# Will this change to a Trainium2 kernel pass its check?

The kernel runs 3 model parts in a row (whispd, granmoe, helium) on the 8 cores of one Trainium2 chip. It is written with Tile and Bass and kept as a source tree under src/, which a build step joins into one file. The check builds it, runs it in the instruction-level simulator with the race detector on, and compares the outputs with a reference. The source before the change passes.

## The change

~~~diff
--- a/src/schedule.py
+++ b/src/schedule.py
@@ -24,9 +24,10 @@
         yield from vectors.loads(k, group)
     yield from gloads.gates(k)
     yield from hloads.trig(k)
-    yield from gloads.loads(k, "g0 u0 [mix2] d0 g1 u1 d1 g2 u2 [low] d2 g3 u3 d3")
+    yield from gloads.loads(k, "g0 u0 [mix2] d0 g1 u1 d1 [low] g2 u2 d2 g3 u3 d3")
     yield from hloads.past(k, "k")
     yield from hloads.weights(k, "qkv")
+    yield Gate("tokens")
     yield from hloads.past(k, "v")
     yield from hloads.weights(k, "o")
 def setup(k):
@@ -85,7 +86,7 @@
         x.gather("mix2", k["mix2"][:], "R p a t -> S p R a t")
     k.vec.widen(hconfig.VECTORS[0], 4)
     rope.finish(k, 7)
-    warm.run(k, 28, 3)
+    warm.run(k, 24, 3)
 def feed_forward(k):
     with opened(k, k["rx3"][:]) as x:
         k.stage("w_out2")
--- a/src/whispd/loads.py
+++ b/src/whispd/loads.py
@@ -13,7 +13,7 @@
 def loads(k):
     w = {n: k.ins[f"whispd_w_{n}"] for n in ("q", "k", "v", "o", "ck", "cv")}
     x, mem = k.ins["whispd_x"], rows(k.ins["whispd_mem"])
-    inward, qk, _ = VECTORS
+    inward, qk, later = VECTORS
     yield Load("x2", x[:2 * LOW, :].rearrange("(i t) d -> t i d", i=2), slice(0, LOW))
     yield Load("x2", x[2 * LOW:, :].rearrange("(i t) d -> t i d", i=2), slice(LOW, HALF))
     yield from vectors.loads(k, inward)
@@ -31,8 +31,8 @@
     yield row(k, "cv")
     for part, src in zip("AB", heads(w["o"])):
         yield Load(f"wo{part}", src)
+    yield from vectors.loads(k, later)
 def second(k):
-    yield from vectors.loads(k, VECTORS[2])
     yield Load("wcq", rows(k.ins["whispd_w_cq"]))
     yield row(k, "co")
     for part, src in zip("AB", heads(k.ins["whispd_w_co"])):
~~~

## Review

The diff moves the marker [low], adds Gate("tokens") and shortens a warm run in src/schedule.py, and moves the later vector loads in src/whispd/loads.py. This read of lines 1 to 80 asks in what order the loads are issued and where the markers and gates are defined or consumed.

~~~text
$ cat -n src/schedule.py | sed -n '1,80p'
1	from concourse.mybir import EngineType
2	from src.common import consts, ids, norms, stream, vectors, warm
3	from src.common.background import Background
4	from src.common.dt import ACT
5	from src.common.exchange import opened
6	from src.common.stream import Gate
7	from src.granmoe import config as gconfig, enter as genter, experts, loads as gloads, plan as gplan, result as gresult, select
8	from src.helium import attn, config as hconfig, enter as henter, loads as hloads, out as hout, past, plan as hplan, qkv as hqkv, rope
9	from src.whispd import config as wconfig, cross_attn, enter, ffn, loads as wloads, masks, memory, plan, qkv, result, self_attn
10	from src.whispd.config import LOW
11	from src.whispd.out_proj import Out
12	STAGES = ["w_in", "w_qkv", "w_self", "w_mix1", "w_out1", "w_cq", "w_cross", "w_mix2", "w_out2", "w_up", "w_down", "w_sum",
13	          "g_in", "g_exp", "g_mix", "h_in", "h_qkv", "h_attn", "h_mix", "h_out", "end"]
14	GROUPS = [*wconfig.VECTORS, *hconfig.VECTORS]
15	SHARDS = {**wconfig.SHARDS, **gconfig.SHARDS, **hconfig.SHARDS}
16	def bufs():
17	    small = [*consts.bufs("w_in", "end"), *ids.bufs("w_in", "end"), *vectors.bufs(GROUPS, "w_in", "h_in")]
18	    return [*small, *plan.BUFS, *gplan.BUFS, *hplan.BUFS]
19	def loads(k):
20	    yield from wloads.loads(k)
21	    yield Gate("keys")
22	    yield from wloads.second(k)
23	    for group in hconfig.VECTORS:
24	        yield from vectors.loads(k, group)
25	    yield from gloads.gates(k)
26	    yield from hloads.trig(k)
27	    yield from gloads.loads(k, "g0 u0 [mix2] d0 g1 u1 d1 g2 u2 [low] d2 g3 u3 d3")
28	    yield from hloads.past(k, "k")
29	    yield from hloads.weights(k, "qkv")
30	    yield from hloads.past(k, "v")
31	    yield from hloads.weights(k, "o")
32	def setup(k):
33	    k.ids = ids.Ids(k.nc)
34	    k.vec = vectors.Vectors(k, GROUPS)
35	    k.stream = stream.Stream(k, loads(k))
36	    k.stage("w_in")
37	    k.nc.scalar.preload_act_table_set(norms.TABLES)
38	    consts.make(k)
39	    ids.load(k)
40	    k.vec.widen(wconfig.VECTORS[0])
41	def late_setup(k):
42	    g = k.nc.gpsimd
43	    masks.run(k)
44	    qkv.clear_queries(k, "q")
45	    g.memset(k["kB"][64:, :], 0.0)
46	    qkv.set_ones(k, k["v1"])
47	    g.memset(k["pT1"][:, :, 96:], 0.0)
48	    qkv.set_ones(k, k["cv0"])
49	    for m in ("mix1", "mix2"):
50	        g.memset(k[m][64:, 1, :], 0.0)
51	    memory.twice(k)
52	def self_attention(k, bg):
53	    with opened(k, k["rx1"][:]) as x:
54	        late_setup(k)
55	        k.stage("w_qkv")
56	        qkv.run(k)
57	        k.stage("w_self")
58	        self_attn.run(k, bg)
59	        k.stage("w_mix1")
60	        x.gather("mix1", k["mix1"][:], "R p a t -> S p R a t")
61	def cross_attention(k, bg, pair, keys, values):
62	    bg.step(6)
63	    pair.to_pair(*keys, memory.ENGINES, 0)
64	    pair.pair_sent("keys", keys[0], memory.ENGINES, 0)
65	    qkv.clear_queries(k, "cq")
66	    k.nc.gpsimd.memset(k["pT2"][:, :, 96:], 0.0)
67	    def fill():
68	        k.vec.widen(wconfig.VECTORS[2], 6)
69	        bg.drain()
70	        pair.to_pair(*values, memory.ENGINES, 1)
71	        pair.pair_sent("values", values[0], memory.ENGINES, 1)
72	    k.stage("w_out1")
73	    out = Out(k, "bo_row")
74	    out.run("rx1", "woA", "woB", enter.own_rows(k), "x_1", "h2", "h2T", "whispd_g_c", "whispd_b_c", fill)
75	    with opened(k, k["rx2"][:]) as x:
76	        k.stage("w_cq")
77	        ffn.constants(k)
78	        cross_attn.queries(k)
79	        k.stage("w_cross")
80	        rope.prepare(k)
~~~

Lines 19 to 31 show the loads order: wloads.loads, Gate keys, second, helium vectors, gates, trig, granmoe weights, past k, helium qkv weights, past v, helium o weights. The Gate class comes from src/common/stream.py by the import at line 6. How does the stream treat a Gate, a bracketed name and a tile slot, and on which engines does it issue loads?

~~~text
$ cat -n src/common/stream.py | sed -n '1,80p'
1	from typing import NamedTuple
2	from src.common import order
3	RING = 24
4	class Load(NamedTuple):
5	    buf: str
6	    src: object
7	    part: object = slice(None)
8	def pieces(buf, src, width=256):
9	    for at in range(0, src.shape[2], width):
10	        cols = slice(at, at + width)
11	        yield Load(buf, src[:, :, cols], (slice(None), slice(None), cols))
12	class Gate(NamedTuple):
13	    mark: str
14	class Stream:
15	    def __init__(self, k, loads):
16	        self.k, self.loads, self.next, self.count = k, list(loads), 0, 0
17	        self.held = None
18	        self.sems = [k.tc.alloc_semaphore(f"load{i}") for i in range(RING)]
19	    def advance(self):
20	        k = self.k
21	        while self.next < len(self.loads):
22	            one = self.loads[self.next]
23	            if isinstance(one, Gate):
24	                if one.mark not in k.marks:
25	                    return
26	                self.held = k.marks[one.mark]
27	                self.next += 1
28	                continue
29	            if not k.arena.open(one.buf):
30	                return
31	            first = self.next
32	            while self.next < len(self.loads) and getattr(self.loads[self.next], "buf", None) == one.buf:
33	                self.next += 1
34	            self.issue(self.loads[first:self.next])
35	    def issue(self, parts):
36	        k, sem = self.k, self.sems[self.count % RING]
37	        self.count += 1
38	        tile = k[parts[0].buf]
39	        with k.tc.tile_critical(name=f"load_{parts[0].buf}", done={(sem, 16 * len(parts)): [tile[:]]}) as section:
40	            for one in parts:
41	                k.nc.sync.dma_start(out=tile[one.part], in_=one.src).then_inc(sem, 16)
42	        if self.held is not None:
43	            order.after(k, section, self.held, "loads wait for the exchange")
44	            self.held = None
~~~

The previous lines of src/schedule.py stopped at 80, inside cross_attention. What remains of the schedule, from mix2 gather through the warm run of the diff to the end, and where is Gate "tokens" or "low" opened?

~~~text
$ cat -n src/schedule.py | sed -n '80,150p'
80	        rope.prepare(k)
81	        select.run(k)
82	        past.zeros(k)
83	        cross_attn.run(k)
84	        k.stage("w_mix2")
85	        x.gather("mix2", k["mix2"][:], "R p a t -> S p R a t")
86	    k.vec.widen(hconfig.VECTORS[0], 4)
87	    rope.finish(k, 7)
88	    warm.run(k, 28, 3)
89	def feed_forward(k):
90	    with opened(k, k["rx3"][:]) as x:
91	        k.stage("w_out2")
92	        out = Out(k, "bco_row")
93	        gelu = lambda: k.nc.scalar.preload_act_table(ACT.Gelu_apprx_tanh)
94	        down = []
95	        def fill():
96	            down.append(ffn.Down(k, (6, 7)))
97	            warm.run(k, 4, 5)
98	        out.run("rx2", "wcoA", "wcoB", k["x_1"], "x_2", "h3", "h3T", "whispd_g_m", "whispd_b_m", fill, gelu)
99	        k.stage("w_up")
100	        ffn.up(k)
101	        k.nc.scalar.preload_act_table_set(norms.TABLES)
102	        k.stage("w_down")
103	        down[0].run()
104	        k.stage("w_sum")
105	        x.gather("low", k["part"][:].rearrange("p c t -> p (c t)"), "R p n -> S p R n")
106	    with opened(k, k["rx3b"][:], stream="side") as x:
107	        x.gather("high", k["partb"][:].rearrange("p c t -> p (c t)"), "R p n -> S p R n")
108	    warm.run(k, 28, 2)
109	def whispd(k):
110	    bg = Background(memory.units(k))
111	    keys, values = ([part(k, j) for j in range(2)] for part in (memory.key_parts, memory.value_parts))
112	    with opened(k, *keys[1], *values[1], stream="pair", sends=2) as pair:
113	        warm.run(k, 3, 7)
114	        found = enter.stats(k)
115	        k.stream.advance()
116	        enter.run(k, *found)
117	        k.vec.widen(wconfig.VECTORS[1], 4)
118	        pair.meet()
119	    self_attention(k, bg)
120	    cross_attention(k, bg, pair, keys, values)
121	    feed_forward(k)
122	def granmoe(k):
123	    with opened(k, k["rx5"][:]) as x:
124	        k.stage("g_in")
125	        genter.run(k, (6, 7))
126	        k.stage("g_exp")
127	        experts.run(k, lambda: genter.token_norms(k, 4))
128	        k.stage("g_mix")
129	        gresult.tokens(k, hconfig.ROWS, 0)
130	        x.gather("tokens", k["y5"][:].rearrange("p c t -> p (c t)"), "R p n -> S p R n", hold=True)
131	    with opened(k, k["rx6"][:], stream="side") as x:
132	        x.scatter("parts", k["yb"][:], "R (S t) d -> S (R t) d")
133	    k.nc.scalar.preload_act_table_set(norms.TABLES)
134	    result.high(k, 1)
135	    result.rows(k, 2)
136	    genter.own_rows(k, 3)
137	    past.run(k)
138	def helium(k):
139	    k.stage("h_in")
140	    henter.run(k)
141	    henter.token_norms(k)
142	    k.stage("h_qkv")
143	    hqkv.run(k)
144	    with opened(k, k["rx8"][:]) as x:
145	        k.stage("h_attn")
146	        attn.run(k)
147	        k.stage("h_mix")
148	        x.gather("heads", k["hmix"][:], "R p n -> S p R n")
149	    with opened(k, k["rx7"][:], stream="side") as x:
150	        gresult.rows(k, 6)
~~~

stream.py lines 19 to 44 answer the order question: a Gate stops the stream until its mark exists in k.marks, then the next load is ordered after the mark; loads go out on nc.sync over 24 ring semaphores. schedule.py line 130 gathers "tokens" with hold=True. The import at schedule.py line 5 leads to exchange.py: where are marks set, and what does hold defer?

~~~text
$ cat -n src/common/exchange.py | sed -n '1,80p'
1	from contextlib import contextmanager
2	from concourse import bass, mybir
3	from concourse.replica_groups import get_hbm_peer
4	from src.common.dt import GROUP
5	ARRIVED, SENT = range(2)
6	class Exchange:
7	    def __init__(self, k, cc, dsts):
8	        self.k, self.cc, self.dsts = k, cc, dsts
9	    def meet(self):
10	        self.cc.wait_entry_barrier(synchronizes=self.dsts)
11	    def broadcast(self, name, src, hold=False, **pattern):
12	        [dst], sems = self.dsts, self.cc.sems
13	        inc = self.cc.remote_dma_broadcast_einops(dst, src, remote_sem=sems[ARRIVED], local_sem=sems[SENT], **pattern)
14	        own = self.k.nc.gpsimd.remote_dma_broadcast_local_sem_inc
15	        self.k.marks[name] = self.cc.wait_inc(sems[SENT], own, acquire_for_writing=[src], block_collective=True)
16	        self.cc.wait_inc(sems[ARRIVED], inc, acquire=[dst], block_collective=hold)
17	    def gather(self, name, src, pattern, hold=False):
18	        self.broadcast(name, src, hold, repeat=pattern)
19	    def scatter(self, name, src, pattern, hold=False):
20	        self.broadcast(name, src, hold, rearrange=pattern)
21	    def to_pair(self, srcs, dsts, engines, turn):
22	        sems = self.cc.sems[2 * turn:2 * turn + 2]
23	        for arm in self.k.tc.SwitchCoreId([mybir.EngineType.Pool], n=128):
24	            peer = get_hbm_peer(arm.pa)
25	            self.cc.remote_dma_fused([
26	                bass.RemoteDMATransfer(
27	                    dma_engine_mask=mask & peer.peer_dma_mask,
28	                    srcs=[src],
29	                    dsts=[bass.Dst(dst, rid=peer.peer_routing_id, pnc=peer.peer_pid, write_sem=sems[ARRIVED].sem)],
30	                )
31	                for dst, src, mask in zip(dsts, srcs, engines, strict=True)
32	            ], local_sem=sems[SENT])
33	        self.cc.wait_inc(sems[ARRIVED], sum(e.bit_count() for e in engines), acquire=dsts)
34	    def pair_sent(self, name, srcs, engines, turn):
35	        n = sum(e.bit_count() for e in engines)
36	        self.k.marks[name] = self.cc.wait_inc(self.cc.sems[2 * turn + SENT], n, acquire_for_writing=srcs, block_collective=True)
37	@contextmanager
38	def opened(k, *dsts, stream=None, sends=1):
39	    with k.tc.collective(replica_groups=GROUP, shared_outs=list(dsts), sems=2 * sends, stream=stream) as cc:
40	        yield Exchange(k, cc, list(dsts))
~~~

schedule.py line 115 calls stream.advance once, and stream.py line 22 onward needs later calls to pass a Gate. Which lines of src/ call advance, set or read marks, order sections, build Gate objects, or define arena.open and the loads of the three networks?

~~~text
$ grep -rnE 'advance\(|marks|Gate\(|order\.after|def open|def after|hold|def stage|def loads|def past|def weights|def trig' src
src/schedule.py:19:def loads(k):
src/schedule.py:21:    yield Gate("keys")
src/schedule.py:115:        k.stream.advance()
src/schedule.py:130:        x.gather("tokens", k["y5"][:].rearrange("p c t -> p (c t)"), "R p n -> S p R n", hold=True)
src/common/ctx.py:8:        self.marks = {}
src/common/ctx.py:11:    def stage(self, name):
src/common/ctx.py:13:        self.stream.advance()
src/common/arena.py:36:    def open(self, name):
src/common/stream.py:12:class Gate(NamedTuple):
src/common/stream.py:19:    def advance(self):
src/common/stream.py:24:                if one.mark not in k.marks:
src/common/stream.py:26:                self.held = k.marks[one.mark]
src/common/stream.py:43:            order.after(k, section, self.held, "loads wait for the exchange")
src/common/order.py:6:def after(k, one, earlier, reason):
src/common/vectors.py:22:    def staged(self):
src/common/vectors.py:30:def loads(k, group):
src/common/exchange.py:11:    def broadcast(self, name, src, hold=False, **pattern):
src/common/exchange.py:15:        self.k.marks[name] = self.cc.wait_inc(sems[SENT], own, acquire_for_writing=[src], block_collective=True)
src/common/exchange.py:16:        self.cc.wait_inc(sems[ARRIVED], inc, acquire=[dst], block_collective=hold)
src/common/exchange.py:17:    def gather(self, name, src, pattern, hold=False):
src/common/exchange.py:18:        self.broadcast(name, src, hold, repeat=pattern)
src/common/exchange.py:19:    def scatter(self, name, src, pattern, hold=False):
src/common/exchange.py:20:        self.broadcast(name, src, hold, rearrange=pattern)
src/common/exchange.py:36:        self.k.marks[name] = self.cc.wait_inc(self.cc.sems[2 * turn + SENT], n, acquire_for_writing=srcs, block_collective=True)
src/common/exchange.py:38:def opened(k, *dsts, stream=None, sends=1):
src/whispd/cross_attn.py:25:                k.marks.setdefault("keys", mm)
src/whispd/cross_attn.py:31:    def weights(self, h, n):
src/whispd/enter.py:24:        k.marks.setdefault("x", norms.row_stats(k, x[:, i, :], 2, st))
src/whispd/self_attn.py:14:def weights(k, h):
src/whispd/loads.py:13:def loads(k):
src/whispd/loads.py:21:    yield Gate("x")
src/granmoe/loads.py:2:def loads(k, parts):
src/granmoe/loads.py:6:            yield Gate(part[1:-1])
src/helium/loads.py:2:def trig(k):
src/helium/loads.py:5:def past(k, n):
src/helium/loads.py:7:def weights(k, names):
~~~

exchange.py line 15 sets the mark to the sender-side wait, and stage in ctx.py line 13 advances the stream; so Gate "tokens" passes at a stage after schedule.py line 130, and line 139 is one. arena.open at arena.py line 36 came up in that grep. When does the arena let a tile open, and what happens at each stage to those whose life ended?

~~~text
$ cat -n src/common/arena.py | sed -n '1,70p'
1	from typing import NamedTuple
2	from src.common.dt import nbytes
3	LIMIT = 200 * 1024
4	STEP = 64
5	class Buf(NamedTuple):
6	    name: str
7	    shape: tuple
8	    dtype: object
9	    first: str
10	    last: str
11	def lay_out(bufs, stages):
12	    at = {s: i for i, s in enumerate(stages)}
13	    span = {b.name: (at[b.first], at[b.last], -(-nbytes(b.shape, b.dtype) // STEP) * STEP) for b in bufs}
14	    assert len(span) == len(bufs), "two buffers of one name"
15	    placed, offsets = [], {}
16	    for b in sorted(bufs, key=lambda b: (span[b.name][0] - span[b.name][1], -span[b.name][2])):
17	        first, last, size = span[b.name]
18	        assert first <= last, b
19	        busy = sorted((o, o + n) for o, n, f, l in placed if f <= last and first <= l)
20	        o = 0
21	        for lo, hi in busy:
22	            if o + size <= lo:
23	                break
24	            o = max(o, hi)
25	        placed.append((o, size, first, last))
26	        offsets[b.name] = o
27	    top = max(o + n for o, n, _, _ in placed)
28	    assert top <= LIMIT, f"SBUF plan takes {top} of {LIMIT} bytes"
29	    return offsets, top
30	class Arena:
31	    def __init__(self, pool, bufs, stages):
32	        self.pool, self.bufs, self.tiles = pool, {b.name: b for b in bufs}, {}
33	        self.at = {s: i for i, s in enumerate(stages)}
34	        self.now = 0
35	        self.offsets, self.top = lay_out(bufs, stages)
36	    def open(self, name):
37	        return self.at[self.bufs[name].first] <= self.now
38	    def __getitem__(self, name):
39	        b = self.bufs[name]
40	        assert self.at[b.first] <= self.now <= self.at[b.last], f"{name} is used outside its stages ({b.first} to {b.last})"
41	        if name not in self.tiles:
42	            self.tiles[name] = self.pool.tile(list(b.shape), b.dtype, name=name, offset=self.offsets[name])
43	        return self.tiles[name]
~~~

schedule.py line 137 runs past.run before the h_in stage of line 139, while the diff places past "v" behind Gate "tokens". Which tiles do the helium loads open, what life does each plan give its tiles, and who reads them?

~~~text
$ grep -rnE 'Buf\(|"h_|"g_|"w_|def |past|yield|vpast|_v' src/helium
src/helium/config.py:13:SHARDS |= {f"helium_{n}_past": (None, SPLIT8, None, None) for n in "kv"}
src/helium/past.py:3:def zeros(k):
src/helium/past.py:5:def run(k, banks=(4, 5, 6)):
src/helium/past.py:10:            nc.tensor.transpose(t[:, i, :], k["kpast"][:, 8 * j + i, :], k["ident"][:])
src/helium/attn.py:4:def run(k):
src/helium/attn.py:30:        nc.tensor.matmul(mix[:, G * b:G * b + G], k["vpast"][:, b, :], k["hp"][:, G * b:G * b + G], start=False, stop=b == B - 1)
src/helium/rope.py:2:def prepare(k):
src/helium/rope.py:11:def finish(k, bank):
src/helium/rope.py:18:def apply(k, ps, x):
src/helium/plan.py:5:    Buf("hwq", (128, DT, G * E), BF16, "g_in", "h_qkv"),
src/helium/plan.py:6:    Buf("hwk", (128, DT, E), BF16, "g_in", "h_qkv"),
src/helium/plan.py:7:    Buf("hwv", (128, DT, E), BF16, "g_in", "h_qkv"),
src/helium/plan.py:8:    Buf("hwo", (128, DT, OUT), BF16, "g_in", "h_out"),
src/helium/plan.py:9:    Buf("kpast", (PAST, B, E), BF16, "g_in", "g_mix"),
src/helium/plan.py:10:    Buf("vpast", (PAST, B, E), BF16, "g_in", "h_attn"),
src/helium/plan.py:11:    Buf("kT", (E, B, PAST), BF16, "g_mix", "h_attn"),
src/helium/plan.py:12:    Buf("trig", (2, 64), BF16, "w_in", "g_exp"),
src/helium/plan.py:13:    Buf("trig2", (2, 128), BF16, "w_cross", "w_mix2"),
src/helium/plan.py:14:    Buf("trig_col", (128, 2), F32, "w_cross", "w_mix2"),
src/helium/plan.py:15:    Buf("swap", (128, 128), F32, "w_cross", "w_mix2"),
src/helium/plan.py:16:    Buf("turn", (128, 128), F32, "w_mix2", "h_qkv"),
src/helium/plan.py:17:    Buf("ones_f", (128, 128), F32, "w_cross", "h_attn"),
src/helium/plan.py:18:    Buf("hx", (128, UNIQUE, B), BF16, "h_in", "h_out"),
src/helium/plan.py:19:    Buf("hxg", (128, DT, N), BF16, "h_in", "h_qkv"),
src/helium/plan.py:20:    Buf("hsq", (128, UNIQUE, B), BF16, "h_in", "h_in"),
src/helium/plan.py:21:    Buf("hxn", (B, UNIQUE, 128), BF16, "h_in", "h_out"),
src/helium/plan.py:22:    Buf("hrstd", (128, N), F32, "h_in", "h_qkv"),
src/helium/plan.py:23:    Buf("hrow", (N, 1), F32, "h_in", "h_qkv"),
src/helium/plan.py:24:    Buf("hq_f", (E, N), F32, "h_qkv", "h_qkv"),
src/helium/plan.py:25:    Buf("hk_f", (E, N), F32, "h_qkv", "h_qkv"),
src/helium/plan.py:26:    Buf("hq", (E, N), BF16, "h_qkv", "h_attn"),
src/helium/plan.py:27:    Buf("hk", (E, N), BF16, "h_qkv", "h_attn"),
src/helium/plan.py:28:    Buf("hv", (N, E), BF16, "h_qkv", "h_attn"),
src/helium/plan.py:29:    Buf("qmask", (E, 25 * N), BF16, "w_cross", "h_attn"),
src/helium/plan.py:30:    Buf("hprod", (E, N), F32, "h_attn", "h_attn"),
src/helium/plan.py:31:    Buf("hdiag", (N, N), BF16, "h_attn", "h_attn"),
src/helium/plan.py:32:    Buf("hnew", (N, N), BF16, "h_attn", "h_attn"),
src/helium/plan.py:33:    Buf("hp", (PAST, N), BF16, "h_attn", "h_attn"),
src/helium/plan.py:34:    Buf("hinv", (E, N), F32, "h_attn", "h_attn"),
src/helium/plan.py:35:    Buf("hmix", (E, N), BF16, "h_attn", "h_mix"),
(57 lines in all)
~~~

arena.py lines 36 to 43 open a tile from its first stage on. plan.py lines 8 and 10 give hwo until h_out and vpast until h_attn, and attn.py line 30 reads vpast; past.py line 10 reads kpast, which the diff leaves ahead of the gate. The late vector loads remain: where does src/common/vectors.py stage them, in which tile, and what frees it?

~~~text
$ cat -n src/common/vectors.py | sed -n '1,60p'
1	from typing import NamedTuple
2	from src.common.arena import Buf
3	from src.common.dt import BF16, F32, P
4	from src.common.stream import Load
5	class Vec(NamedTuple):
6	    name: str
7	    size: int
8	    major: str = "p"
9	    @property
10	    def tiles(self):
11	        return -(-self.size // P)
12	class Group(NamedTuple):
13	    name: str
14	    vecs: tuple
15	    @property
16	    def major(self):
17	        return self.vecs[0].major
18	    @property
19	    def columns(self):
20	        return sum(v.tiles for v in self.vecs)
21	    @property
22	    def staged(self):
23	        if self.major == "p":
24	            return (P, self.columns)
25	        return (self.columns, P) if self.major == "c" else (len(self.vecs), self.vecs[0].size)
26	def bufs(groups, first, last):
27	    for g in groups:
28	        yield Buf(g.name + "_b", g.staged, BF16, first, last)
29	        yield Buf(g.name, (P, g.columns), F32, first, last)
30	def loads(k, group):
31	    at = 0
32	    for i, v in enumerate(group.vecs):
33	        src = k.ins[v.name]
34	        if v.major == "p":
35	            yield Load(group.name + "_b", src[:].rearrange("(p c) -> p c", p=P), (slice(None), slice(at, at + v.tiles)))
36	        elif v.major == "c":
37	            yield Load(group.name + "_b", src[:].rearrange("(r c) -> r c", c=P), slice(at, at + v.tiles))
38	        else:
39	            yield Load(group.name + "_b", src[:].rearrange("(r c) -> r c", r=1), slice(i, i + 1))
40	        at += v.tiles
41	class Vectors:
42	    def __init__(self, k, groups):
43	        self.k, self.at = k, {}
44	        for g in groups:
45	            at = 0
46	            for i, v in enumerate(g.vecs):
47	                self.at[v.name] = (g.name, i, len(g.vecs)) if g.major == "r" else (g.name, at, 1)
48	                at += v.tiles
49	    def widen(self, group, bank=None):
50	        nc, b, out = self.k.nc, self.k[group.name + "_b"], self.k[group.name]
51	        if group.major == "p":
52	            nc.gpsimd.tensor_copy(out[:], b[:])
53	            return
54	        n, width = b.shape
55	        ident = self.k["ident"][:n, :n]
56	        t = self.k.banks.tile(bank, (P, group.columns), BF16, "vec_t")
57	        for c in range(-(-width // P)):
58	            w = min(P, width - c * P)
59	            nc.tensor.transpose(t[:w, c * n:(c + 1) * n], b[:, c * P:c * P + w], ident)
60	            nc.vector.tensor_copy(out[:w, c * n:(c + 1) * n], t[:w, c * n:(c + 1) * n])
~~~

The diff moves vectors.loads from second to the end of loads in src/whispd/loads.py, and the earlier grep put a Gate "x" at line 21 there. Which loads surround the moved one?

~~~text
$ cat -n src/whispd/loads.py | sed -n '1,45p'
1	from src.common import vectors
2	from src.common.stream import Gate, Load, pieces
3	from src.whispd.config import COLS, HALF, KT, LOW, VECTORS
4	def wide(w):
5	    return w[:, :].rearrange("(p c) n -> p c n", c=KT)
6	def rows(w):
7	    return w[:, :].rearrange("(k p) n -> p k n", p=128)
8	def row(k, name):
9	    return Load(f"b{name}_row", k.ins[f"whispd_b_{name}"][:].rearrange("(r c) -> r c", r=1))
10	def heads(w):
11	    w = w[:, :].rearrange("(g j) n -> j g n", j=COLS)
12	    return w[:128], w[128:]
13	def loads(k):
14	    w = {n: k.ins[f"whispd_w_{n}"] for n in ("q", "k", "v", "o", "ck", "cv")}
15	    x, mem = k.ins["whispd_x"], rows(k.ins["whispd_mem"])
16	    inward, qk, _ = VECTORS
17	    yield Load("x2", x[:2 * LOW, :].rearrange("(i t) d -> t i d", i=2), slice(0, LOW))
18	    yield Load("x2", x[2 * LOW:, :].rearrange("(i t) d -> t i d", i=2), slice(LOW, HALF))
19	    yield from vectors.loads(k, inward)
20	    yield Load("wq", wide(w["q"]))
21	    yield Gate("x")
22	    yield Load("wk", wide(w["k"]))
23	    yield from vectors.loads(k, qk)
24	    yield Load("wv", wide(w["v"]))
25	    yield row(k, "v")
26	    yield Load("mem0", mem[:, :3, :])
27	    yield Load("wck", wide(w["ck"]))
28	    yield Load("mem1", mem[:, 3:, :])
29	    yield row(k, "o")
30	    yield Load("wcv", wide(w["cv"]))
31	    yield row(k, "cv")
32	    for part, src in zip("AB", heads(w["o"])):
33	        yield Load(f"wo{part}", src)
34	def second(k):
35	    yield from vectors.loads(k, VECTORS[2])
36	    yield Load("wcq", rows(k.ins["whispd_w_cq"]))
37	    yield row(k, "co")
38	    for part, src in zip("AB", heads(k.ins["whispd_w_co"])):
39	        yield from pieces(f"wco{part}", src)
40	    yield row(k, "down")
41	    for n in ("up", "down"):
42	        yield from pieces(f"w{n}", rows(k.ins[f"whispd_w_{n}"]))
~~~

whispd/loads.py shows the late vector group was the first load after Gate "keys" and becomes the last before it, so the order of loads and their ring semaphores stay; vectors.py line 28 gives the staging an own tile, whose stages w_in to h_in come from schedule.py line 17. Open: warm.run, which edge order.after adds, and the lives of the granmoe weights g2 and u2. What do their lines show?

~~~text
$ grep -rnE '^(src/)?.*(n_warm|warm|def run\(k, n|add_dep|earlier|matmul\(t|Buf\("?f?"[gud][0-3{]|part\[1|yield Load\(|nosync|sync\b|pool\()' src
src/main.py:6:    with tc.sbuf_pool(name="arena", bufs=1) as sbuf, tc.sbuf_pool(name="small", bufs=1) as small, tc.psum_pool(name="banks", bufs=1) as psum:
src/schedule.py:2:from src.common import consts, ids, norms, stream, vectors, warm
src/schedule.py:88:    warm.run(k, 28, 3)
src/schedule.py:97:            warm.run(k, 4, 5)
src/schedule.py:108:    warm.run(k, 28, 2)
src/schedule.py:113:        warm.run(k, 3, 7)
src/schedule.py:154:    warm.run(k, 4, 1)
src/common/warm.py:3:    ps = k.banks.tile(bank, (128, 512), F32, "warm_ps")
src/common/stream.py:11:        yield Load(buf, src[:, :, cols], (slice(None), slice(None), cols))
src/common/stream.py:41:                k.nc.sync.dma_start(out=tile[one.part], in_=one.src).then_inc(sem, 16)
src/common/order.py:6:def after(k, one, earlier, reason):
src/common/order.py:7:    k.tc.add_manual_dep(ins_of(one), ins_of(earlier).name, SYNC, reason=reason)
src/common/order.py:8:def behind(k, one, earlier, reason):
src/common/order.py:9:    k.tc.add_manual_dep(ins_of(one), ins_of(earlier).name, QUEUE, reason=reason)
src/common/vectors.py:35:            yield Load(group.name + "_b", src[:].rearrange("(p c) -> p c", p=P), (slice(None), slice(at, at + v.tiles)))
src/common/vectors.py:37:            yield Load(group.name + "_b", src[:].rearrange("(r c) -> r c", c=P), slice(at, at + v.tiles))
src/common/vectors.py:39:            yield Load(group.name + "_b", src[:].rearrange("(r c) -> r c", r=1), slice(i, i + 1))
src/whispd/result.py:18:        k.nc.sync.dma_start(out=k.outs[0][at:at + n, :], in_=out[:])
src/whispd/self_attn.py:1:from src.common import softmax, warm
src/whispd/self_attn.py:45:    warm.run(k, 2, 4)
src/whispd/loads.py:17:    yield Load("x2", x[:2 * LOW, :].rearrange("(i t) d -> t i d", i=2), slice(0, LOW))
src/whispd/loads.py:18:    yield Load("x2", x[2 * LOW:, :].rearrange("(i t) d -> t i d", i=2), slice(LOW, HALF))
src/whispd/loads.py:20:    yield Load("wq", wide(w["q"]))
src/whispd/loads.py:22:    yield Load("wk", wide(w["k"]))
src/whispd/loads.py:24:    yield Load("wv", wide(w["v"]))
src/whispd/loads.py:26:    yield Load("mem0", mem[:, :3, :])
src/whispd/loads.py:27:    yield Load("wck", wide(w["ck"]))
src/whispd/loads.py:28:    yield Load("mem1", mem[:, 3:, :])
src/whispd/loads.py:30:    yield Load("wcv", wide(w["cv"]))
src/whispd/loads.py:33:        yield Load(f"wo{part}", src)
src/whispd/loads.py:36:    yield Load("wcq", rows(k.ins["whispd_w_cq"]))
src/granmoe/result.py:17:    k.nc.sync.dma_start(out=k.outs[1][:, :], in_=k["rx7"][:])
src/granmoe/loads.py:6:            yield Gate(part[1:-1])
src/granmoe/loads.py:8:        src = k.ins[f"granmoe_w_{names[part[0]]}"][int(part[1]), :, :].rearrange("(k p) f -> p k f", p=128)
src/granmoe/loads.py:9:        yield Load("w" + part, src)
src/granmoe/loads.py:11:    yield Load("gates", k.ins["granmoe_gates"][:, :])
src/helium/attn.py:25:    nc.tensor.matmul(total[:], k["ones"][:N, :], k["hnew"][:], start=True, stop=False)
src/helium/attn.py:26:    nc.tensor.matmul(total[:], k["ones"][:], k["hp"][:], start=False, stop=True)
src/helium/loads.py:4:        yield Load("trig", k.ins[f"helium_{n}"][:, :], slice(i, i + 1))
src/helium/loads.py:6:    yield Load(f"{n}past", k.ins[f"helium_{n}_past"][:, 0, :, :].rearrange("b s e -> s b e"))
(42 lines in all)
~~~

The order edge, the tile_critical section with a done semaphore (stream.py line 39) and wait_inc with block_collective (exchange.py lines 15 and 16) stay to be read. Where do the library files define them?

~~~text
$ grep -rnE 'block_collective|def tile_critical|def wait_inc|def collective\(|semaphore.*(reuse|reus)|done:' lib/concourse
(library or docs, not printed)
~~~

order.py line 7 makes the gate edge a SYNC dependency; granmoe/loads.py line 9 names the loads wg2 and wu2, whose plan lives those lines did not show. The library grep pointed to tile.py lines 727 to 806 for wait_inc and tile_rust.pyi line 849 for tile_critical. Which engine executes the wait that the gates use, and can later work hold it back?

~~~text
$ cat -n lib/concourse/tile.py | sed -n '727,806p'
(library or docs, not printed)
~~~

tile.py lines 727 to 806 show that a wait with block_collective=True executes on Pool and holds the later sends, signals and waits of its own collective, and that the group deadlocks if the sends the wait counts include one of those held sends, or if a peer cannot make a counted send until such a held send has reached it. Those lines did not cover how tile_critical guards a ring semaphore, which stays open. What does the check report for the moved loads, the added gate and the shorter warm run?

## Verdict

1. The change moves Gate "low" ahead of g2 and u2, adds Gate "tokens" before the vpast and hwo loads, lets the late whispd vectors load before Gate "keys", and cuts one warm run from 28 to 24.
2. Load order: the late vectors were first behind Gate "keys" and become last before it. stream.py line 36 counts issued loads, not gates, so each load keeps its ring semaphore.
3. Memory: the plan does not change. schedule.py line 17 gives the staging tile the stages w_in to h_in; plan.py keeps vpast until h_attn and hwo until h_out. Opening them later takes no bytes from another tile.
4. Missed load: marks["tokens"] is set by schedule.py line 130, and the stage h_in at line 139 advances the stream. attn.py line 30 reads vpast after that; past.py line 10 reads kpast, which is loaded ahead of the gate. "low" is set at line 105, before g_in and the experts.
5. Blocking: the mark is the sender-side Pool wait (exchange.py line 15). The send of y5 likely needs neither vpast nor hwo, and the send of part likely not g2 or u2.
6. Open: how tile_critical orders reuse of the 24 ring semaphores was not read, nor the lives of wg2 and wu2, nor the body of warm.run. The moved gates mostly delay loads; the one advanced load comes before its ring slot is reused. This weighs most and likely holds.

Forecast: passes.

## The check

~~~text
tile_stack_whispd_granmoe_helium.py: 47 modules, 1344 lines
Relative error of output 0 in the simulator: 4.686e-03
Relative error of output 1 in the simulator: 4.886e-03
Relative error of output 2 in the simulator: 5.819e-03
1 passed
~~~

## What the pass rests on

The changed kernel passed, which leaves open why. The diff keeps the kpast load ahead of Gate "tokens", while past.run at schedule.py line 137 reads it before the stage h_in at line 139. In src/common/ctx.py, does stage move the arena's clock before it advances the stream?

~~~text
$ grep -rnE . src/common/ctx.py
1:from src.common.arena import Arena
2:from src.common.banks import Banks
3:class Ctx:
4:    def __init__(self, tc, ins, outs, sbuf, psum, bufs, stages):
5:        self.tc, self.nc, self.ins, self.outs = tc, tc.nc, ins, outs
6:        self.arena = Arena(sbuf, bufs, stages)
7:        self.banks = Banks(psum)
8:        self.marks = {}
9:    def __getitem__(self, name):
10:        return self.arena[name]
11:    def stage(self, name):
12:        self.arena.now = self.arena.at[name]
13:        self.stream.advance()
~~~

The lines of plan.py give kpast the stages g_in to g_mix. Which lines of src/ name kpast or call past.run, so that a load at h_in would come after them?

~~~text
$ grep -rnE 'kpast|past\.run|past\(' src
src/schedule.py:28:    yield from hloads.past(k, "k")
src/schedule.py:31:    yield from hloads.past(k, "v")
src/schedule.py:138:    past.run(k)
src/helium/past.py:10:            nc.tensor.transpose(t[:, i, :], k["kpast"][:, 8 * j + i, :], k["ident"][:])
src/helium/plan.py:9:    Buf("kpast", (PAST, B, E), BF16, "g_in", "g_mix"),
src/helium/loads.py:5:def past(k, n):
~~~

ctx.py lines 12 and 13 move the arena clock before the stream advances, and the grep over src/ shows past.py line 10 as the one reader of kpast, called at schedule.py line 138. With the kpast load moved behind Gate "tokens", does the kernel fail at the build, and with which message?

The order of the loads around Gate "tokens" guards kpast. The mark is set at the g_mix gather, but the stream next advances at h_in, while past.run reads kpast between the two. With the kpast load behind the gate, past.run is traced on a tile that nothing has filled. At h_in the arena clock stands past g_mix, the last stage of kpast in plan.py line 9, so Stream.issue should meet the assertion in arena.py line 40 and the build should stop there, unless Tile refuses the earlier read of the unfilled tile first.

~~~diff
--- a/src/schedule.py
+++ b/src/schedule.py
@@ -25,9 +25,9 @@
     yield from gloads.gates(k)
     yield from hloads.trig(k)
     yield from gloads.loads(k, "g0 u0 [mix2] d0 g1 u1 d1 [low] g2 u2 d2 g3 u3 d3")
-    yield from hloads.past(k, "k")
     yield from hloads.weights(k, "qkv")
     yield Gate("tokens")
+    yield from hloads.past(k, "k")
     yield from hloads.past(k, "v")
     yield from hloads.weights(k, "o")
 def setup(k):
~~~

Refused at the build: an AssertionError from arena.py line 40 saying that kpast is used outside its stages (g_in to g_mix), raised from Stream.issue at the stage h_in. No simulation runs.

~~~text
tile_stack_whispd_granmoe_helium.py: 47 modules, 1344 lines
src/main.py:9: in tile_stack_whispd_granmoe_helium_kernel
src/schedule.py:166: in schedule__run
src/schedule.py:140: in schedule__helium
src/common/ctx.py:13: in stage
src/common/stream.py:34: in advance
src/common/stream.py:38: in issue
src/common/ctx.py:10: in __getitem__
src/common/arena.py:40: in __getitem__
E   AssertionError: kpast is used outside its stages (g_in to g_mix)
1 failed
~~~

## Why

In src/schedule.py the new Gate "tokens" stands behind the kpast load and ahead of vpast and hwo. The gather that sets its mark is traced after the stage g_mix begins, and Stream.advance is next called at h_in. There vpast and hwo are still within their plan stages, to h_attn and h_out, and attn.py line 30 reads vpast later, while kpast ended at g_mix. With the kpast load moved behind the gate, the build stopped at h_in with the AssertionError of arena.py line 40. That run bears out the stage limit; no run isolates the moved Gate "low", the earlier late-vector load, the ring semaphores or the shorter warm run. In these runs kpast held when loaded ahead of any wait for "tokens", and failed behind it, its last stage being over when the gate opened.

Read before the verdict: src/schedule.py:1-80, src/common/stream.py:1-80, src/schedule.py:80-150, src/common/exchange.py:1-80, src/common/arena.py:1-70, src/common/vectors.py:1-60, src/whispd/loads.py:1-45, lib/concourse/tile.py:727-806.
